# Will this change to a Trainium2 kernel pass its check?

The kernel runs 3 model parts in a row (falcon, hunyuan, whisper) on the 8 cores of one Trainium2 chip. It is written with Tile and Bass and kept as a source tree under src/, which a build step joins into one file. The check builds it, runs it in the instruction-level simulator with the race detector on, and compares the outputs with a reference. The source before the change passes.

## The change

~~~diff
--- a/src/common/memory_map.py
+++ b/src/common/memory_map.py
@@ -1,7 +1,7 @@
 from src.common.types import KB
 SBUF_BYTES = 207 * KB + 512
 PHASES = (
-    "f_ln", "f_att0", "f_att1", "f_up0", "f_down0", "f_up1", "f_down1", "f_end",
+    "f_ln", "f_att0", "f_att1", "f_up0", "f_down0", "f_up1", "f_down1", "f_tail", "f_end",
     "h_qkv", "h_att", "h_out", "h_cq", "h_co", "h_norm", "h_up", "h_down",
     "w_self", "w_cross", "w_mlp",
 )
@@ -22,22 +22,24 @@
     "x2_0": (116.5, 4, "f_att1", "f_down0"), "x2_1": (120.5, 4, "f_att1", "f_end"),
     "xn2": (124.5, 2, "f_att1", "f_up0"), "send2": (126.5, 4, "f_att0", "f_up0"),
     "b_down": (130.5, 2, "f_att1", "f_up0"), "b_o": (196.5, 2, "f_att0", "f_up0"),
-    "w_up0": (132.5, 16, "f_att0", "f_up1"), "w_up1": (0, 16, "f_up0", "f_up1"), "w_down": (16, 32, "f_up0", "f_down1"),
+    "w_up0": (132.5, 16, "f_att0", "f_up1"), "w_up1": (0, 16, "f_up0", "f_up1"), "w_down": (16, 32, "f_up0", "f_tail"),
     "h2_0": (172.5, 16, "f_att1", "f_up0"), "h2_1": (52.5, 16, "f_up0", "f_up1"),
-    "hid_0": (188.5, 8, "f_up0", "f_down0"), "hid_1": (68.5, 8, "f_up1", "f_down1"),
+    "hid_0": (188.5, 8, "f_up0", "f_down0"), "hid_1": (68.5, 8, "f_up1", "f_tail"),
     "stage": (76.5, 16, "f_down0", "f_end"), "parts": (94.5, 16, "f_down0", "f_end"),
-    "rows": (148.5, 16, "f_down0", "f_end"), "sum4": (168.5, 8, "f_down0", "f_end"),
+    "rows": (148.5, 16, "f_down0", "f_end"), "sum4": (168.5, 8, "f_down0", "f_tail"),
 }
 HUNYUAN = {
     "x_lo": (176.5, 11, "f_down0", "h_qkv"), "x_hi": (52.5, 5.5, "f_down1", "h_qkv"), "x_own": (124.5, 2.75, "f_down0", "h_out"),
     "w_q": (48, 3.78125, "f_down1", "h_qkv"), "w_k": (11, 3.78125, "f_down1", "h_qkv"), "w_v": (188.5, 3.78125, "f_down1", "h_qkv"),
     "w_mod01": (127.25, 11, "f_down1", "f_down1"), "w_mod2": (140.75, 5.5, "f_down1", "h_qkv"),
-    "b_qkv": (58, 1.03125, "f_down1", "h_qkv"), "keep": (194, 4.5, "f_down1", "h_down"), "heads": (110.5, 8.09375, "f_down1", "h_att"),
+    "b_qkv": (118.625, 1.03125, "f_down1", "h_qkv"), "keep": (194, 4.5, "f_down1", "h_down"), "heads": (110.5, 8.09375, "f_down1", "h_att"),
     "xh": (0, 11, "f_down1", "h_qkv"), "hT": (16, 16.5, "f_end", "h_qkv"),
-    "zn": (36, 2.75, "f_end", "h_out"), "z": (43.5, 4.125, "f_end", "h_out"), "text": (127.25, 13.5, "h_qkv", "h_out"),
+    "zn": (36, 2.75, "f_end", "h_out"), "z": (43.5, 4.125, "f_end", "h_out"), "text": (127.25, 13.5, "f_tail", "h_out"),
     "pt": (176.5, 13.5, "h_att", "h_att"), "mix": (190, 2.0625, "h_att", "h_att"),
     "Kall": (94.25, 8, "h_qkv", "h_co"), "Vall": (102.25, 5.5625, "h_qkv", "h_co"), "mixg": (78.5, 5.5, "h_qkv", "h_out"),
-    "w_o": (146.25, 30.25, "h_qkv", "h_out"), "w_cq": (0, 30.25, "h_att", "h_cq"), "w_co": (48, 30.25, "h_att", "h_co"),
+    "w_o0": (59, 5.5, "f_tail", "h_out"), "w_o12": (64.5, 11, "f_end", "h_out"), "w_o34": (164.5, 11, "f_end", "h_out"),
+    "w_o5": (38.75, 2.75, "f_end", "h_out"), "w_cq": (0, 30.25, "h_att", "h_cq"),
+    "w_co01": (48, 11, "h_att", "h_co"), "w_co2345": (59, 19.25, "h_cq", "h_co"),
     "keep2": (198.5, 5.125, "h_qkv", "h_down"),
     "mixT": (30.5, 2.0625, "h_out", "h_out"), "u": (33, 3, "h_out", "h_out"),
     "xpT": (113.3125, 4.125, "h_out", "h_up"), "x1T": (117.4375, 4.125, "h_out", "h_co"), "x1b": (121.5625, 2.0625, "h_out", "h_cq"),
--- a/src/common/weights.py
+++ b/src/common/weights.py
@@ -5,11 +5,15 @@
 def by_partition(ap):
     return ap.rearrange("(p t) n -> p t n", p=P)
 class Weight:
-    def __init__(self, L, name, n, cols, per=None, region=None, at=0):
-        self.per = per = per or n
-        self.chunks = [
-            (k, L.sb(name, [P, min(per, n - k), cols], BF16, region or name, at + 2 * cols * k)) for k in range(0, n, per)
-        ]
+    def __init__(self, L, name, n, cols, per=None, region=None):
+        self.L, self.name, self.n, self.cols, self.per, self.chunks = L, name, n, cols, per or n, []
+        for place in region if isinstance(region, list) else [(region or name, None)]:
+            self.place(*place)
+    def place(self, region, count=None):
+        first = self.per * len(self.chunks)
+        for k in [*range(first, self.n, self.per)][:count]:
+            shape = [P, min(self.per, self.n - k), self.cols]
+            self.chunks.append((k, self.L.sb(self.name, shape, BF16, region, 2 * self.cols * (k - first))))
     def __getitem__(self, key):
         rows, k, cols = key
         if isinstance(k, slice):
@@ -18,8 +22,8 @@
         return self.chunks[k // self.per][1][rows, k % self.per, cols]
     def tiles(self):
         return [tile for _, tile in self.chunks]
-    def loads(self, src, **how):
-        return [Load(tile, [(tile[:], src[:, k:k + tile.shape[1], :])], **how) for k, tile in self.chunks]
+    def loads(self, src, first=0, **how):
+        return [Load(tile, [(tile[:], src[:, k:k + tile.shape[1], :])], **how) for k, tile in self.chunks[first:]]
 def row_of(ap):
     return ap.rearrange("(o n) -> o n", o=1)
 def rows_of(ap, width=P):
--- a/src/falcon/mlp.py
+++ b/src/falcon/mlp.py
@@ -116,10 +116,10 @@
     if last:
         guest, enter = L.fill.emit, L.arena.enter
         run_steps(
-            (compute, 0), (guest,), (compute, 1), (guest,), (finish, 0), (pass_on, 0), (compute, 2), (guest,), (finish, 1),
-            (pass_on, 1), (compute, 3), (guest,), (compute, 4), (enter, "f_end"),
+            (compute, 0), (guest,), (compute, 1), (guest,), (enter, "f_tail"), (finish, 0), (pass_on, 0), (compute, 2), (guest,),
+            (finish, 1), (pass_on, 1), (compute, 3), (guest,), (compute, 4), (enter, "f_end"),
             (guest,), (finish, 2, True), (pass_on, 2), (guest,), (finish, 3, True), (pass_on, 3), (finish, 4, True), (pass_on, 4),
-            (collect, 1), (collect, 2), (collect, 4),
+            (guest,), (collect, 1), (collect, 2), (collect, 4),
         )
         L.fill.drain()
     else:
--- a/src/hunyuan/layer.py
+++ b/src/hunyuan/layer.py
@@ -3,7 +3,6 @@
 from src.common.elementwise import add, repeated
 from src.common.exchange import gather, send
 from src.common.ordering import run_steps
-from src.common.stream import Gate
 from src.common.types import ACT, ALU, BF16, F32
 from src.common.vectors import Columns
 from src.hunyuan.attn import alloc_attention, early_max, self_attention
@@ -15,7 +14,7 @@
     alloc_ffn, down_finish, down_matmul, gate_rows, own_gate, prepare_up, residual_rows, split_gate, up_first, up_second,
 )
 from src.hunyuan.output import centre, co_part, o_group, residual_base, spread, turn_mix
-from src.hunyuan.plan import first_section, load_down, load_mod345_up, load_o, second_section, text_section
+from src.hunyuan.plan import first_section, late_section, load_co, load_down, load_mod345_up, load_o, second_section, text_section
 from src.hunyuan.qkv import alloc_heads, alloc_qkv_phase, ln_apply, ln_moments, ln_roots, qk_turn, qkv_matmul, qkv_norm, turn_tiles
 from src.hunyuan.vectors import mod_finish, mod_matvec, silu_cond, turn_head_vectors, turn_vectors
 COLS = [slice(128 * j, 128 * j + 128) for j in range(33)]
@@ -30,7 +29,7 @@
     first_section(L, behind=x.tile(0)[:, 0:1])
     alloc_qkv_phase(L)
     alloc_heads(L)
-    for unit in (begin_mod01, mod01, first_rows, finish_mod01, first_tiles, more_tiles):
+    for unit in (begin_mod01, mod01, first_rows, finish_mod01, first_tiles, more_tiles, last_rows):
         host.fill.add(unit, L)
 def begin_mod01(L):
     silu_cond(L)
@@ -41,6 +40,7 @@
     ln_roots(L, 0)
     turn_head_vectors(L)
 def first_rows(L):
+    text_section(L, behind=L.m01[:])
     for tt in range(4):
         ln_apply(L, tt)
 def finish_mod01(L):
@@ -53,6 +53,8 @@
 def more_tiles(L):
     turn_tiles(L, 2, 3)
     qkv_matmul(L, 0)
+def last_rows(L):
+    load_o(L, behind=L.x.tile(5)[:, 1023:1024])
 def mod2(L):
     mod_matvec(L, "mod2", L.wm2, COLS[0:KT], L.part2[:])
     gather(L, L.m2[:], L.part2[:])
@@ -67,24 +69,22 @@
     L.Vall = L.sb("Vall", [128, 8, 2, 2, E + 1], BF16, "Vall")
     L.mixg = Ring(L, "mixg", [HALF, 8, SL], BF16, 2).all()
     L.exchange.open([L.m2, L.Kall, L.Vall, *L.mixg], 5)
-    text_section(L)
-    load_o(L)
+    late_section(L)
     alloc_attention(L)
     L.kc = L.keep("kc", [128, 2, M_TXT], BF16)
     L.vc = L.keep("vc", [128, 2, 2, E + 1], BF16)
     nc.gpsimd.memset(L.vc[:, :, :, E:E + 1], 1.0)
     nc.gpsimd.memset(L.kc[64:128, :, :], 0.0)
     run_steps(
-        (qkv_norm, L, 0), (qkv_matmul, L, 1), (qkv_norm, L, 1), (qk_turn, L, 0), (qkv_matmul, L, 2), (qkv_norm, L, 2), (qk_turn, L, 1),
-        (ln_moments, L, 1, 0, 3), (qkv_matmul, L, 3), (qkv_norm, L, 3), (qk_turn, L, 2), (ln_moments, L, 1, 3), (ln_roots, L, 1),
-        (qk_turn, L, 3), (ln_apply, L, 4), (ln_apply, L, 5), (turn_tiles, L, 4, 5), (mod2, L), (early_max, L, 0), (qkv_matmul, L, 4),
-        (qkv_norm, L, 4), (qkv_matmul, L, 5), (qkv_norm, L, 5), (qk_turn, L, 4), (early_max, L, 1), (qk_turn, L, 5),
+        (qkv_norm, L, 0), (qkv_matmul, L, 1), (ln_moments, L, 1, 0, 3), (qkv_matmul, L, 2), (qkv_norm, L, 1), (qk_turn, L, 0),
+        (ln_moments, L, 1, 3), (ln_roots, L, 1), (qkv_matmul, L, 3), (qkv_norm, L, 2), (ln_apply, L, 4), (ln_apply, L, 5),
+        (qk_turn, L, 1), (turn_tiles, L, 4, 5), (mod2, L), (qkv_norm, L, 3), (qkv_matmul, L, 4), (qk_turn, L, 2), (qk_turn, L, 3),
+        (qkv_matmul, L, 5), (qkv_norm, L, 4), (early_max, L, 0), (qkv_norm, L, 5), (qk_turn, L, 4), (early_max, L, 1), (qk_turn, L, 5),
     )
     self_attention(L, lambda: keep_warm(L, 3, "pv"), lambda: text_turn(L))
 def output(L):
     nc = L.nc
-    gate = Gate(L.tc, "cross_values")
-    second_section(L, gate)
+    second_section(L)
     nc.scalar.preload_act_table_set("natural_log_exp_and_others")
     L.xpT = L.sb("xpT", [128, KT, OWN], F32, "xpT")
     L.x1T = L.sb("x1T", [128, KT, OWN], F32, "x1T")
@@ -101,7 +101,6 @@
     turn_mix(L, 1)
     text_gain(L)
     text_share(L)
-    gate.open(nc.gpsimd, L.Vall[:])
     for g in range(0, KT, 4):
         o_group(L, g)
 def cross(L):
@@ -116,9 +115,11 @@
     L.exchange.open([L.m345, *L.cAll, L.rall, L.x2tok], 6)
     L.x2T = L.xpT
     alloc_cross(L)
+    load_co(L, behind=L.Vall[:])
+    load_mod345_up(L)
     run_steps(
         (cq_group, L, 0), (add_b_co, L), (cq_group, L, 1), (cq_norm, L, 0), (cq_group, L, 2), (cq_norm, L, 1), (cross_scores, L, 0),
-        (cq_group, L, 3), (cq_norm, L, 2), (cross_scores, L, 1), (cross_turn, L, 0), (load_mod345_up, L, L.Vall[:]), (cross_scores, L, 2),
+        (cq_group, L, 3), (cq_norm, L, 2), (cross_scores, L, 1), (cross_turn, L, 0), (cross_scores, L, 2),
         (cross_values, L, 0), (cq_norm, L, 3), (cross_turn, L, 1), (cross_scores, L, 3), (cross_values, L, 1), (cross_turn, L, 2),
         (keep_warm, L, 2, "mix2"), (turn_mix2, L, 0, 5), (cross_values, L, 2), (cross_turn, L, 3), (co_part, L, 0, 5),
         (cross_values, L, 3), (turn_mix2, L, 5, 8), (mod345, L), (co_part, L, 5, 8), (turn_mix2, L, 8, KT), (keep_warm, L, 1, "var"),
--- a/src/hunyuan/plan.py
+++ b/src/hunyuan/plan.py
@@ -28,9 +28,8 @@
         Load(L.memx, [(L.memx[:], by_tile(L.ins["mem"]))]),
         Load(L.wckv, [(L.wckv[:, i, :, :], by_partition(L.ins[n])) for i, n in enumerate(("w_ck", "w_cv"))]),
     ]
-def square(L, name, rows=by_tile):
-    w = Weight(L, name, KT, D, per=2)
-    return w, w.loads(rows(L.ins[name]))
+def square(L, name, region=None):
+    return Weight(L, name, KT, D, per=2, region=region)
 def late_vectors(L):
     ins = L.ins
     L.late_rows = Rows(L.cols, L.keep("late_rows", [83, 128], BF16), tuple(COLUMNS))
@@ -55,19 +54,26 @@
     L.stream.section("hunyuan_first", [
         cond_row(L), m01, [w_q, w_v], [*mod01_bias(L), *head_vectors(L)], m2, [w_k, *qkv_bias(L)],
     ], behind=behind)
-def text_section(L):
-    L.stream.section("hunyuan_text", [text(L), late_vectors(L)])
-def load_o(L):
-    L.wo, loads = square(L, "w_o", by_partition)
-    L.stream.plain("hunyuan_o", loads)
-def second_section(L, gate):
-    L.wcq, cq = square(L, "w_cq")
-    L.wco, co = square(L, "w_co")
-    L.stream.section("hunyuan_second", [cq, co[:4], gate, co[4:]])
-def load_mod345_up(L, behind):
+def text_section(L, behind):
+    L.wo = square(L, "w_o", [("w_o0", 1)])
+    L.stream.section("hunyuan_text", [text(L), L.wo.loads(by_partition(L.ins["w_o"]))], behind=behind)
+def load_o(L, behind):
+    L.wo.place("w_o12", 2)
+    L.wo.place("w_o34", 2)
+    L.wo.place("w_o5")
+    L.stream.plain("hunyuan_o", L.wo.loads(by_partition(L.ins["w_o"]), 1), behind)
+def late_section(L):
+    L.stream.section("hunyuan_late", [late_vectors(L)])
+def second_section(L):
+    L.wcq, L.wco = square(L, "w_cq"), square(L, "w_co", [("w_co01", 2)])
+    L.stream.section("hunyuan_second", [L.wcq.loads(by_tile(L.ins["w_cq"])), L.wco.loads(by_tile(L.ins["w_co"]))])
+def load_co(L, behind):
+    L.wco.place("w_co2345")
+    L.stream.plain("hunyuan_co", L.wco.loads(by_tile(L.ins["w_co"]), 2), behind)
+def load_mod345_up(L):
     L.wm345, m345 = w_mod(L, 3 * D, 3 * D, "w_mod345")
     L.wup = Weight(L, "w_up", KT, HID, per=3)
-    L.stream.plain("w_mod345", [*m345, *L.wup.loads(by_tile(L.ins["w_up"]))], behind)
+    L.stream.plain("w_mod345", [*m345, *L.wup.loads(by_tile(L.ins["w_up"]))])
 def load_down(L, behind):
     L.wdn = Weight(L, "w_down", HT, D, per=2)
     L.stream.plain("hunyuan_down", L.wdn.loads(by_tile(L.ins["w_down"])), behind)
~~~

## Review

In src/common/memory_map.py the diff moves w_o and b_qkv to new places, splits w_co on its old bytes, lets text begin earlier on its old bytes, and adds a phase f_tail. This look asks which tiles hold those bytes in which phases, and how the map turns a place into a tile.

~~~text
$ cat -n src/common/memory_map.py | sed -n '1,80p'
1	from src.common.types import KB
2	SBUF_BYTES = 207 * KB + 512
3	PHASES = (
4	    "f_ln", "f_att0", "f_att1", "f_up0", "f_down0", "f_up1", "f_down1", "f_end",
5	    "h_qkv", "h_att", "h_out", "h_cq", "h_co", "h_norm", "h_up", "h_down",
6	    "w_self", "w_cross", "w_mlp",
7	)
8	class Region:
9	    def __init__(self, lo, size, first, last):
10	        self.lo, self.size, self.used = int(lo), int(size), 0
11	        self.first, self.last = PHASES.index(first), PHASES.index(last)
12	def regions_of(layer, table):
13	    return {f"{layer}.{name}": Region(lo * KB, size * KB, first, last) for name, (lo, size, first, last) in table.items()}
14	FALCON = {
15	    "w_q": (0, 8, "f_ln", "f_att1"), "w_k": (8, 8, "f_ln", "f_att1"), "w_v": (16, 8, "f_ln", "f_att1"),
16	    "qk": (24, 8, "f_ln", "f_att1"), "v": (32, 4.5, "f_ln", "f_att1"), "alibi": (36.5, 16, "f_ln", "f_att1"),
17	    "w_o": (52.5, 64, "f_ln", "f_att1"),
18	    "early": (116.5, 32, "f_ln", "f_ln"),
19	    "neg": (148.5, 12, "f_ln", "f_att1"), "weights": (160.5, 6, "f_ln", "f_att1"), "wT": (166.5, 6, "f_ln", "f_att1"),
20	    "hag01": (172.5, 16, "f_ln", "f_att0"), "hag2": (188.5, 8, "f_ln", "f_att1"),
21	    "ln": (196.5, 2, "f_ln", "f_ln"), "keep": (198.5, 7.5, "f_ln", "f_end"),
22	    "x2_0": (116.5, 4, "f_att1", "f_down0"), "x2_1": (120.5, 4, "f_att1", "f_end"),
23	    "xn2": (124.5, 2, "f_att1", "f_up0"), "send2": (126.5, 4, "f_att0", "f_up0"),
24	    "b_down": (130.5, 2, "f_att1", "f_up0"), "b_o": (196.5, 2, "f_att0", "f_up0"),
25	    "w_up0": (132.5, 16, "f_att0", "f_up1"), "w_up1": (0, 16, "f_up0", "f_up1"), "w_down": (16, 32, "f_up0", "f_down1"),
26	    "h2_0": (172.5, 16, "f_att1", "f_up0"), "h2_1": (52.5, 16, "f_up0", "f_up1"),
27	    "hid_0": (188.5, 8, "f_up0", "f_down0"), "hid_1": (68.5, 8, "f_up1", "f_down1"),
28	    "stage": (76.5, 16, "f_down0", "f_end"), "parts": (94.5, 16, "f_down0", "f_end"),
29	    "rows": (148.5, 16, "f_down0", "f_end"), "sum4": (168.5, 8, "f_down0", "f_end"),
30	}
31	HUNYUAN = {
32	    "x_lo": (176.5, 11, "f_down0", "h_qkv"), "x_hi": (52.5, 5.5, "f_down1", "h_qkv"), "x_own": (124.5, 2.75, "f_down0", "h_out"),
33	    "w_q": (48, 3.78125, "f_down1", "h_qkv"), "w_k": (11, 3.78125, "f_down1", "h_qkv"), "w_v": (188.5, 3.78125, "f_down1", "h_qkv"),
34	    "w_mod01": (127.25, 11, "f_down1", "f_down1"), "w_mod2": (140.75, 5.5, "f_down1", "h_qkv"),
35	    "b_qkv": (58, 1.03125, "f_down1", "h_qkv"), "keep": (194, 4.5, "f_down1", "h_down"), "heads": (110.5, 8.09375, "f_down1", "h_att"),
36	    "xh": (0, 11, "f_down1", "h_qkv"), "hT": (16, 16.5, "f_end", "h_qkv"),
37	    "zn": (36, 2.75, "f_end", "h_out"), "z": (43.5, 4.125, "f_end", "h_out"), "text": (127.25, 13.5, "h_qkv", "h_out"),
38	    "pt": (176.5, 13.5, "h_att", "h_att"), "mix": (190, 2.0625, "h_att", "h_att"),
39	    "Kall": (94.25, 8, "h_qkv", "h_co"), "Vall": (102.25, 5.5625, "h_qkv", "h_co"), "mixg": (78.5, 5.5, "h_qkv", "h_out"),
40	    "w_o": (146.25, 30.25, "h_qkv", "h_out"), "w_cq": (0, 30.25, "h_att", "h_cq"), "w_co": (48, 30.25, "h_att", "h_co"),
41	    "keep2": (198.5, 5.125, "h_qkv", "h_down"),
42	    "mixT": (30.5, 2.0625, "h_out", "h_out"), "u": (33, 3, "h_out", "h_out"),
43	    "xpT": (113.3125, 4.125, "h_out", "h_up"), "x1T": (117.4375, 4.125, "h_out", "h_co"), "x1b": (121.5625, 2.0625, "h_out", "h_cq"),
44	    "cross": (30.5, 17.4375, "h_cq", "h_norm"), "w_mod345": (127.25, 16.5, "h_cq", "h_co"), "w_up": (146.25, 16.5, "h_cq", "h_up"),
45	    "qc": (78.5, 3, "h_cq", "h_co"), "cT": (81.5, 2.0625, "h_cq", "h_norm"), "x2rows": (83.5625, 2.75, "h_cq", "h_up"),
46	    "rall": (86.3125, 3, "h_cq", "h_up"), "x2tok": (89.3125, 2.0625, "h_cq", "h_down"), "cAll": (176.5, 16.5, "h_cq", "h_up"),
47	    "gate": (0, 5.5, "h_co", "h_norm"), "w_down": (5.5, 16.5, "h_norm", "h_down"), "hid": (22, 9, "h_up", "h_down"),
48	    "part": (31, 8.25, "h_down", "h_down"), "u3": (39.25, 4.5, "h_up", "h_up"), "xb": (45.5, 2.0625, "h_up", "h_up"),
49	    "t4": (39.25, 5.5, "h_down", "h_down"), "o": (44.75, 0.75, "h_down", "h_down"),
50	    "recv": (48, 16.5, "h_up", "h_down"), "outg": (64.5, 13.75, "h_up", "h_down"),
51	}
52	WHISPER = {
53	    "x": (162.75, 2.75, "h_up", "w_self"), "rows": (165.5, 4, "h_up", "w_mlp"),
54	    "w_k": (91.5, 6.25, "h_up", "w_self"), "w_v": (97.75, 6.25, "h_up", "w_self"), "w_q": (104, 6.25, "h_up", "w_self"),
55	    "gb_a": (110.25, 2.5, "h_up", "w_self"), "gb_cm": (142.5, 2.5, "h_up", "w_self"), "w_o": (138.75, 3.75, "h_up", "w_self"),
56	    "w_ck": (117.5, 6.25, "h_up", "w_cross"), "mem": (123.75, 15, "h_up", "w_cross"),
57	    "w_cq": (146.25, 6.25, "h_down", "w_cross"), "w_cv": (152.5, 6.25, "h_down", "w_cross"), "w_co": (158.75, 3.75, "h_down", "w_cross"),
58	    "w_up": (176.5, 12.5, "h_down", "w_mlp"), "w_down": (48, 12.5, "w_self", "w_mlp"),
59	    "memT": (0, 15, "w_self", "w_cross"), "Vaug": (15, 7.5, "w_self", "w_cross"), "KTp": (22.5, 4.5, "w_self", "w_cross"),
60	    "act_self": (78.5, 8.25, "h_down", "w_self"),
61	    "rec": (27, 15.75, "w_self", "w_mlp"), "act": (60.5, 18, "w_self", "w_mlp"), "act2": (78.5, 3.5, "w_cross", "w_mlp"),
62	    "pT": (189, 5.75, "w_cross", "w_cross"),
63	    "const": (169.5, 2.5, "h_up", "w_mlp"), "keep": (194.75, 3, "w_self", "w_mlp"),
64	}
65	PROGRAM = {"const": (206, 1.5, "f_ln", "w_mlp")}
66	REGIONS = {
67	    **regions_of("falcon", FALCON), **regions_of("hunyuan", HUNYUAN), **regions_of("whisper", WHISPER), **regions_of("program", PROGRAM),
68	}
69	PSUM = {
70	    "falcon": {"acc": (0, 1), "s": (2, 3, 4), "pt": (5, 6), "o": (7,), "mlp": (0, 2, 1, 3), "sum": (7, 6), "warm": (7,)},
71	    "hunyuan": {
72	        "cond": (5,), "mod01": (6,), "heads": (7,), "mod2": (7,), "warm": (7,),
73	        "ln": (0, 1, 2), "qk": (3, 4), "v": (5, 6), "turn": (7,),
74	        "early_max": ((4, 6, 7), (0, 1, 2)), "late_max": ((3, 5, 4), (0, 1, 5)), "max": (0, 1), "scores": (2, 4), "row": (7,), "pv": (6,),
75	        "text": (0, 1), "text_kv": (4, 5), "late_vectors": (6,), "residual": (1, 2), "mix": (3,), "text_gain": (6,), "o": (0, 1, 2),
76	        "cq": (0, 1), "rms": (2,), "cross": (3, 4, 7, 3, 0, 1, 4, 7), "turn_p": (5,), "cross_pv": (6,), "mix2": (2,),
77	        "co": (0, 1, 7), "mod345": (3,), "mean": (3,), "gate": (5, 6, 5), "var": (4,), "bias_up": (7,),
78	        "up": (0, 1, 2, 3, 4, 5), "rows": (6, 7), "down": ((0, 1, 2), (3, 4, 5)), "sum": (0,),
79	    },
80	    "whisper": {"k0": (0,), "k1": (1,), "k2": (2,), "t0": (3,), "S0": (4,), "S0a": (4,), "S0b": (5,), "S1": (6,), "S1a": (6,), "S1b": (7,)},
~~~

The map answers who shares the bytes: on the printed phases, falcon sum4 (168.5 to 176.5) meets w_o34 (164.5 to 175.5), and it now ends at f_tail instead of f_end. The text tile follows w_mod01 at 127.25. This look at src/common/arena.py asks what entering a phase does to a tile that is still used, and what waits a reused place gets.

~~~text
$ cat -n src/common/arena.py | sed -n '1,80p'
1	from src.common.memory_map import PHASES, REGIONS, check_map
2	from src.common.types import KB, P, bytes_of
3	BANK_BYTES = 2048
4	class Arena:
5	    def __init__(self, tc, stack):
6	        check_map()
7	        self.sbuf = stack.enter_context(tc.sbuf_pool(name="arena", bufs=1))
8	        self.psum = stack.enter_context(tc.psum_pool(name="banks", bufs=1))
9	        self.serial = 0
10	        self.enter(PHASES[0])
11	    def enter(self, first, last=None):
12	        self.now = PHASES.index(first), PHASES.index(last or first)
13	    def unique(self, name):
14	        self.serial += 1
15	        return f"{name}_{self.serial}"
16	    def tile(self, name, shape, dtype, region, at=0):
17	        r, need = REGIONS[region], bytes_of(shape, dtype)
18	        assert at % 32 == 0 and at + need <= r.size, f"{name}: {at} + {need} bytes do not fit into {region} ({r.size})"
19	        assert r.first <= self.now[1] and self.now[0] <= r.last, f"{name}: {region} does not live in {PHASES[self.now[0]]}"
20	        r.used = max(r.used, at + need)
21	        return self.sbuf.tile(shape, dtype, name=self.unique(name), offset=r.lo + at)
22	    def bank(self, name, shape, dtype, bank):
23	        assert shape[0] <= P and BANK_BYTES * bank + bytes_of(shape, dtype) <= 8 * BANK_BYTES, (name, shape, bank)
24	        return self.psum.tile(shape, dtype, name=self.unique(name), offset=BANK_BYTES * bank)
25	    def close(self):
26	        slack = {name: (r.size, r.used) for name, r in REGIONS.items() if r.size - r.used >= KB}
27	        assert not slack, f"(bytes, used): {slack}"
28	class Shelf:
29	    def __init__(self, L, *regions):
30	        self.L, self.used = L, dict.fromkeys(regions, 0)
31	    def take(self, size):
32	        region = next((r for r, used in self.used.items() if used + size <= self.L.size_of(r)), None)
33	        assert region, f"no {size} bytes left in {self.used}"
34	        at, self.used[region] = self.used[region], self.used[region] + size
35	        return region, at
36	    def tile(self, name, shape, dtype):
37	        return self.L.sb(name, shape, dtype, *self.take(bytes_of(shape, dtype)))
38	    def ring(self, name, shape, dtype, n):
39	        return Ring(self.L, name, shape, dtype, n, *self.take(n * bytes_of(shape, dtype)))
40	class Ring:
41	    def __init__(self, L, name, shape, dtype, n, region=None, at=0):
42	        self.L, self.name, self.shape, self.dtype = L, name, shape, dtype
43	        self.n, self.region, self.at, self.turn = n, region or name, at, 0
44	    def next(self):
45	        at, self.turn = self.at + self.turn % self.n * bytes_of(self.shape, self.dtype), self.turn + 1
46	        return self.L.sb(self.name, self.shape, self.dtype, self.region, at)
47	    def all(self):
48	        return [self.next() for _ in range(self.n)]
49	class BankRing:
50	    def __init__(self, L, use, shape, dtype):
51	        self.L, self.use, self.shape, self.dtype, self.turn = L, use, shape, dtype, 0
52	    def next(self):
53	        i, self.turn = self.turn % len(self.L.banks(self.use)), self.turn + 1
54	        return self.L.bank(self.use, self.shape, self.dtype, i)
~~~

The arena lines show that entering a phase only sets the pair that tile() asserts against, and tiles are placed by offset in one pool. Since tile() asserts a region's phases when a tile is allocated, falcon's mlp decides whether sum4, hid_1 and w_down are used after their new last phase. Where in src/falcon/mlp.py are they allocated, read and written relative to compute, finish and collect?

~~~text
$ cat -n src/falcon/mlp.py | sed -n '52,131p'
52	        self.at = 2 * N_CORES * lo
53	        self.parts = L.sb("parts", [P, N_CORES, width], BF16, "parts", self.at)
54	        self.rows, self.cols = rows, slice(rows_lo, rows_lo + width)
55	def down_block(L, block):
56	    width, hid = block.width, L.hid[block.c]
57	    stage = L.sb("stage", [P, 2, CT, width], BF16, "stage", block.at)
58	    tokens = lambda f, i: hid[f][:].rearrange("p (r i) -> p i r", i=CT)[:, i, :]
59	    cols = lambda f: L.w_down[:, f, :].rearrange("p (h n) -> p h n", h=2)[:, :, block.lo:block.lo + width]
60	    steps = []
61	    for i, bank in enumerate(L.mlp_banks):
62	        ps = bank[:, :2 * width].rearrange("p (h n) -> p h n", h=2)
63	        empty = lambda i=i, ps=ps: L.nc.scalar.copy(stage[:, :, i, :], ps)
64	        steps.append(Step(bank, ps, [(tokens(f, i), cols(f)) for f in range(FT)], empty, [stage] if i == CT - 1 else []))
65	    L.pipelines.run("down", steps, [*hid, *L.w_down.tiles()])
66	    return stage
67	def send_partials(L, block, stage):
68	    batch = Batch(L)
69	    for h in range(2):
70	        batch.send(block.parts[64 * h:64 * h + 64], stage[:, h], counted=True, rearrange="R (S a) i f -> S (a i) R f")
71	    batch.wait([block.parts[:]])
72	def finish_block(L, block, on_pe=False):
73	    width, parts, out = block.width, block.parts, block.rows[:, 0, block.cols]
74	    residual = L.x2[block.c][:].rearrange("p n f -> p (n f)")[:, block.lo:block.lo + width]
75	    if on_pe:
76	        how = {"bank": L.bank("sum", [P, width], F32, block.slot % 2)[:]}
77	    else:
78	        how = {"scratch": L.sb("sum4", [P, 4, width], F32, "sum4", 4 * KB * (block.slot % 2))[:]}
79	    L.exchange.beside_signals(finish_sums(L, out, parts, residual, **how))
80	def store_rows(L, rows, c, lo):
81	    out = L.out[c * CTOK:(c + 1) * CTOK, :].rearrange("(t r a) (h n) -> h t a r n", t=CT, r=N_CORES, h=2)
82	    for h in range(2):
83	        for t in range(CT):
84	            p0 = 64 * h + SHARE * t
85	            L.nc.sync.dma_start(out=out[h, t, :, :, lo:lo + rows.shape[2]], in_=rows[p0:p0 + SHARE])
86	def blocks_of(L, c):
87	    stores = [(HB, HB), (HB,), (HB // 2, HB // 2)] if c == CHUNKS - 1 else [(HB, HB), (HB, HB)]
88	    blocks, store_after, lo = [], {}, 0
89	    for widths in stores:
90	        store_lo = lo
91	        rows = L.sb("rows", [P, N_CORES, sum(widths)], BF16, "rows", 2 * N_CORES * lo)
92	        for width in widths:
93	            blocks.append(Block(L, c, lo, width, len(blocks), rows, lo - store_lo))
94	            lo += width
95	        store_after[len(blocks) - 1] = (rows, store_lo)
96	    return blocks, store_after
97	def down_chunk(L, c):
98	    last = c == CHUNKS - 1
99	    blocks, store_after = blocks_of(L, c)
100	    end = len(blocks) - 1
101	    batch_ends = (2, end) if last else (end,)
102	    L.hand_over.reserve(c, len(batch_ends))
103	    L.exchange.open([b.parts for b in blocks] + [b.rows for b in blocks], len(blocks) + len(store_after), counted=True)
104	    def pass_on(n):
105	        L.hand_over.send(c, blocks[n].rows[:, 0, blocks[n].cols], blocks[n].lo, blocks[n].width)
106	        if n in batch_ends:
107	            L.hand_over.finish(c)
108	    def collect(n):
109	        rows, lo = store_after[n]
110	        slot = lambda r: rows[:, r, :]
111	        to_rank_0(L, slot, slot(0), [rows[:, 1:, :]], lambda: store_rows(L, rows, c, lo), in_place=True)
112	    def compute(n):
113	        send_partials(L, blocks[n], down_block(L, blocks[n]))
114	    def finish(n, on_pe=False):
115	        finish_block(L, blocks[n], on_pe)
116	    if last:
117	        guest, enter = L.fill.emit, L.arena.enter
118	        run_steps(
119	            (compute, 0), (guest,), (compute, 1), (guest,), (finish, 0), (pass_on, 0), (compute, 2), (guest,), (finish, 1),
120	            (pass_on, 1), (compute, 3), (guest,), (compute, 4), (enter, "f_end"),
121	            (guest,), (finish, 2, True), (pass_on, 2), (guest,), (finish, 3, True), (pass_on, 3), (finish, 4, True), (pass_on, 4),
122	            (collect, 1), (collect, 2), (collect, 4),
123	        )
124	        L.fill.drain()
125	    else:
126	        for n in range(end + 1):
127	            compute(n)
128	            finish(n)
129	            if n:
130	                pass_on(n - 1)
131	            if n - 1 in store_after:
~~~

The mlp lines answer sum4: src/falcon/mlp.py line 78 allocates it only without on_pe, which finish 0 and 1 are, both before f_end; compute 4 also precedes f_end. The seventh guest runs last_rows ahead of collect 1. The diff guards loads through L.stream with behind, so what does src/common/stream.py do with behind, which queue issues the loads, and what did Gate hold?

~~~text
$ cat -n src/common/stream.py | sed -n '1,80p'
1	from src.common.ordering import hold_until, start_after
2	RING = 16
3	class Load:
4	    def __init__(self, tile, dmas, queue="sync", piece=None):
5	        self.tile, self.dmas, self.queue, self.how = tile, dmas, queue, {"max_dma_last_dim": piece} if piece else {}
6	    def start(self, nc):
7	        for out, in_ in self.dmas:
8	            yield getattr(nc, self.queue).dma_start(out=out, in_=in_, **self.how)
9	class Gate:
10	    def __init__(self, tc, name):
11	        self.sem = tc.alloc_semaphore("gate_" + name)
12	    def emit(self, nc):
13	        nc.sync.wait_ge(self.sem, 1)
14	    def open(self, engine, ap):
15	        hold_until(engine, ap).then_inc(self.sem, 1)
16	class ActFirst:
17	    def __init__(self, tc):
18	        self.sem = tc.alloc_semaphore("act_first")
19	    def emit(self, nc):
20	        nc.scalar.sem_inc(self.sem, 1)
21	        nc.sync.wait_ge(self.sem, 1)
22	class Stream:
23	    def __init__(self, tc):
24	        self.tc, self.nc = tc, tc.nc
25	        self.sems = [tc.alloc_semaphore(f"stream{i}") for i in range(RING)]
26	        self.turn, self.loaded = 0, set()
27	    def take_sem(self):
28	        sem, self.turn = self.sems[self.turn % RING], self.turn + 1
29	        return sem
30	    def section(self, name, items, after=None, behind=None):
31	        if behind is not None:
32	            hold_until(self.nc.sync, behind)
33	        groups = [(item, self.take_sem() if isinstance(item, list) else None) for item in items]
34	        assert sum(sem is not None for _, sem in groups) <= RING, name
35	        done = {
36	            (sem, 16 * sum(len(load.dmas) for load in item)): list({id(load.tile): load.tile for load in item}.values())
37	            for item, sem in groups if sem is not None
38	        }
39	        with self.nc.named_scope("load_" + name), self.tc.tile_critical(name="load_" + name, done=done) as section:
40	            for item, sem in groups:
41	                if sem is None:
42	                    item.emit(self.nc)
43	                    continue
44	                for load in item:
45	                    for dma in self.start(load):
46	                        dma.then_inc(sem, 16)
47	        if after is not None:
48	            start_after(self.tc, section, after, "a section of loads between two exchanges")
49	    def plain(self, name, loads, behind=None):
50	        with self.nc.named_scope("load_" + name):
51	            if behind is not None:
52	                hold_until(self.nc.sync, behind)
53	            for load in loads:
54	                for _ in self.start(load):
55	                    pass
56	    def start(self, load):
57	        self.loaded |= {in_.tensor.name for _, in_ in load.dmas}
58	        return load.start(self.nc)
59	    def close(self, ins):
60	        missing = {name for name, ap in ins.items() if ap[:].tensor.name not in self.loaded}
61	        assert not missing, f"never loaded: {sorted(missing)}"
~~~

The stream lines show that behind calls hold_until on nc.sync ahead of the loads, that sections use a ring of 16 semaphores with done counts, and that Gate held sync inside the critical section. This grep asks where hold_until, start_after, the hand-over that fills x, late_rows and L.m01 are defined and used across src.

~~~text
$ grep -rnE 'def (hold_until|start_after|run_steps|late_columns)|class (HandOver|Columns|Rows|Batch|Exchange)|hand_over|x\.tile\(|\.m01\b|late_rows|stream\.(section|plain)|def (qkv_matmul|qkv_norm|qk_turn|early_max|mod_matvec|ln_moments)|Kall\[|turn_vectors' src
src/hunyuan/cross.py:37:    send(L, L.Kall[0:E], L.kc[0:E], repeat="R p h k -> S p R h k")
src/hunyuan/cross.py:87:            contract(nc, s[:, k, :], [(L.qc[0:E, h, :], L.Kall[0:E, h // 2, h % 2, :])])
src/hunyuan/layer.py:20:from src.hunyuan.vectors import mod_finish, mod_matvec, silu_cond, turn_head_vectors, turn_vectors
src/hunyuan/layer.py:27:    L.m01, L.part01, L.mod01 = L.keep("m01", [128, 8, 22]), L.keep("part01", [128, 22]), L.keep("mod01", [128, 22])
src/hunyuan/layer.py:29:    L.exchange.reserve([L.m01])
src/hunyuan/layer.py:30:    first_section(L, behind=x.tile(0)[:, 0:1])
src/hunyuan/layer.py:40:    gather(L, L.m01[:], L.part01[:])
src/hunyuan/layer.py:47:    mod_finish(L, L.m01[:], L.mod01[:], L.b01[:])
src/hunyuan/layer.py:96:    turn_vectors(L)
src/hunyuan/attn.py:53:def early_max(L, n):
src/hunyuan/plan.py:36:    L.late_rows = Rows(L.cols, L.keep("late_rows", [83, 128], BF16), tuple(COLUMNS))
src/hunyuan/plan.py:39:    return [L.late_rows.load(ins, {"b_mod": rows_of(ins["b_mod"][2 * D:])}), Load(L.bckv, spread)]
src/hunyuan/plan.py:55:    L.stream.section("hunyuan_first", [
src/hunyuan/plan.py:59:    L.stream.section("hunyuan_text", [text(L), late_vectors(L)])
src/hunyuan/plan.py:62:    L.stream.plain("hunyuan_o", loads)
src/hunyuan/plan.py:66:    L.stream.section("hunyuan_second", [cq, co[:4], gate, co[4:]])
src/hunyuan/plan.py:70:    L.stream.plain("w_mod345", [*m345, *L.wup.loads(by_tile(L.ins["w_up"]))], behind)
src/hunyuan/plan.py:73:    L.stream.plain("hunyuan_down", L.wdn.loads(by_tile(L.ins["w_down"])), behind)
src/hunyuan/vectors.py:23:def mod_matvec(L, which, pieces, cols, part):
src/hunyuan/vectors.py:44:def turn_vectors(L):
src/hunyuan/vectors.py:45:    L.late_rows.turn(L, L.bank("late_vectors", [128, 96], BF16))
src/hunyuan/qkv.py:34:def ln_moments(L, group, first=0, last=4):
src/hunyuan/qkv.py:38:            L.nc.vector.bn_stats(L.st[tt][:, 6 * i:6 * i + 6], L.x.tile(tt)[:, slice(*parts[i])])
src/hunyuan/qkv.py:50:    normalise(L.nc, L.xn[tt][:], L.x.tile(tt), st[:, 24:25], st[:, 26:27])
src/hunyuan/qkv.py:61:def qkv_matmul(L, tt):
src/hunyuan/qkv.py:69:def qkv_norm(L, tt):
src/hunyuan/qkv.py:77:def qk_turn(L, tt):
src/whisper/plan.py:48:    L.stream.section("whisper_first", [
src/whisper/plan.py:56:    L.stream.section("whisper_e1", [mem_tiles(L, 5, piece=PIECE), head_weight(L, "w_cq", piece=PIECE)], L.passed["e1"])
src/whisper/plan.py:58:    L.stream.section("whisper_norm_c", [head_weight(L, "w_cv"), [*up_weight(L), *out_weight(L, "w_co")]], L.passed["norm_c"])
src/whisper/plan.py:60:    L.stream.section("whisper_maxima", [down_weight(L)], L.passed["maxima"])
src/common/handover.py:4:class RowsHandOver:
src/common/handover.py:34:class ColumnsHandOver:
src/common/vectors.py:5:class Columns:
src/common/vectors.py:13:class Rows:
src/common/exchange.py:4:class Exchange:
src/common/exchange.py:31:class Batch:
src/common/ordering.py:8:def start_after(tc, inst, before, reason):
src/common/ordering.py:13:def hold_until(engine, ap):
src/common/ordering.py:15:def run_steps(*steps):
(56 lines in all)
~~~

The grep places hold_until and start_after at lines 13 and 8 of src/common/ordering.py and the qkv steps at lines 61, 69 and 77 of src/hunyuan/qkv.py; lines 38 and 50 of that file read x tiles. The diff reorders those steps: qkv_matmul 1 now precedes qkv_norm 1 by another matmul. Which banks and tiles do matmul, norm and turn take per tt, and what releases them?

~~~text
$ cat -n src/hunyuan/qkv.py | sed -n '10,89p'
10	    (range(4, 6), [(0, 512), (1024, D), (512, 768), (768, 1024)]),
11	)
12	def alloc_qkv_phase(L):
13	    L.xn, L.acc, L.qk_z, L.qk_roots = {}, {}, {}, {}
14	    L.ln_stats = [L.keep("ln_stats", [P, len(tts), 27]) for tts, _ in GROUPS]
15	    L.st = {tt: stats[:, i, :] for stats, (tts, _) in zip(L.ln_stats, GROUPS) for i, tt in enumerate(tts)}
16	    L.xh = Ring(L, "xh", [P, D], BF16, 4)
17	    L.z = Ring(L, "z", [P, 4, E], F32, 3)
18	    L.zn = Ring(L, "zn", [P, 4, E], BF16, 4)
19	    L.squares = L.kept.ring("squares", [P, E], BF16, 2)
20	    L.square_sums = L.kept.ring("square_sums", [P, 4], F32, 4)
21	    L.ln_banks = BankRing(L, "ln", [P, 1024], BF16)
22	    L.qk_banks = BankRing(L, "qk", [P, 2, SL], F32)
23	    L.v_banks = BankRing(L, "v", [P, SL], F32)
24	    L.turn_banks = BankRing(L, "turn", [P, 4, P], BF16)
25	def alloc_heads(L):
26	    nc, heads = L.nc, Shelf(L, "heads")
27	    L.qT, L.kT = heads.tile("qT", [P, 2, T], BF16), heads.tile("kT", [P, 2, T], BF16)
28	    L.V = heads.tile("V", [P, NT, 2, E + 1], BF16)
29	    nc.gpsimd.memset(L.qT[64:128, :, :], 0.0)
30	    nc.gpsimd.memset(L.kT[64:128, :, :], 0.0)
31	    nc.gpsimd.memset(L.kT[96:97, :, :], 1.0)
32	    nc.gpsimd.memset(L.V[:, :, :, E:E + 1], 1.0)
33	@scoped
34	def ln_moments(L, group, first=0, last=4):
35	    tts, parts = GROUPS[group]
36	    for i in range(first, last):
37	        for tt in tts:
38	            L.nc.vector.bn_stats(L.st[tt][:, 6 * i:6 * i + 6], L.x.tile(tt)[:, slice(*parts[i])])
39	    if last == len(parts):
40	        for tt in tts:
41	            L.nc.vector.bn_aggr(L.st[tt][:, 24:26], L.st[tt][:, 0:24])
42	@scoped
43	def ln_roots(L, group):
44	    stats = L.ln_stats[group]
45	    rsqrt(L.nc, stats[:, :, 26], stats[:, :, 25], L.eps)
46	@scoped
47	def ln_apply(L, tt):
48	    st = L.st[tt]
49	    L.xn[tt] = L.xh.next()
50	    normalise(L.nc, L.xn[tt][:], L.x.tile(tt), st[:, 24:25], st[:, 26:27])
51	@scoped
52	def turn_tiles(L, *tts):
53	    width = P * len(tts)
54	    view = lambda bank: bank[:, 0:4 * width].rearrange("p (k c) -> p k c", c=width)
55	    groups = [(view(L.ln_banks.next()), act, range(k, min(k + 4, KT))) for k, act in ((0, False), (4, True), (8, False))]
56	    turn_groups(L, groups, lambda k: [L.xn[tt][:, k::KT] for tt in tts])
57	    cols = slice(P * tts[0], P * tts[0] + width)
58	    scale, shift = (lambda k: L.mod01[:, KT + k:KT + k + 1]), (lambda k: L.mod01[:, k:k + 1])
59	    scale_groups(L, groups, lambda k: L.hT[:, k, cols], scale, shift)
60	@scoped
61	def qkv_matmul(L, tt):
62	    nc = L.nc
63	    qk, v = L.acc[tt] = L.qk_banks.next(), L.v_banks.next()
64	    for k in range(KT):
65	        h = L.hT[:, k, P * tt:P * tt + P]
66	        accumulate(nc, [(qk[:, i, :], h, L.wqkv[i][:, k, :], i == 0 and k == 0, k == KT - 1) for i in range(2)])
67	        contract(nc, v[:], [(h, L.wqkv[2][:, k, :])], opens=k == 0, closes=k == KT - 1)
68	@scoped
69	def qkv_norm(L, tt):
70	    nc, (qk, v) = L.nc, L.acc[tt]
71	    z = L.qk_z[tt] = L.z.next()
72	    by_head = lambda ap: ap.rearrange("p (a e) -> p a e", e=E)
73	    add(nc, z[:], qk[:].rearrange("p a (h e) -> p (a h) e", e=E), by_head(L.bqkv[:, 0:2 * SL]))
74	    add(nc, L.V[:, tt, :, 0:E], by_head(v[:]), by_head(L.bqkv[:, 2 * SL:3 * SL]))
75	    L.qk_roots[tt] = head_roots(L, z[:], L.squares, L.square_sums)
76	@scoped
77	def qk_turn(L, tt):
78	    nc, bank, zn = L.nc, L.turn_banks.next(), L.zn.next()
79	    scale_heads(nc.vector, zn[:], L.qk_z[tt][:], L.qk_roots[tt])
80	    turn_blocks(L, bank[0:E], [zn[:, i, :] for i in range(4)])
81	    cols = slice(P * tt, P * tt + P)
82	    nc.scalar.copy(L.qT[0:E, :, cols], bank[0:E, 0:2, :])
83	    nc.scalar.activation(L.kT[0:E, :, cols], bank[0:E, 2:4, :], ACT.Copy, scale=L.gk[:, 0:1])
~~~

The qkv lines show two qk banks and two v banks rotating: tt 5 falls on index 1 of each, which are banks 4 and 6 in the printed PSUM map, and norm 5 reads them at lines 73 and 74. The diff puts early_max 0 between matmul 5 and norm 5. Which banks does src/hunyuan/attn.py lines 52 onward take for early_max 0, and who reads them?

~~~text
$ cat -n src/hunyuan/attn.py | sed -n '14,80p'
14	    L.score_banks = BankRing(L, "scores", [P, 2, NB], F32)
15	    L.pt = Ring(L, "pt", [P, NT, Q], BF16, 3)
16	    L.mix = Ring(L, "mix", [P, 3, SL], BF16, 2)
17	    L.neg = L.kept.ring("neg", [P, 3, 2], F32, 4)
18	    L.neg_bf = L.kept.ring("neg_bf", [P, 3], BF16, 4)
19	    L.rec = L.kept.ring("rec", [P, 3], F32, 2)
20	    mixes = [L.mix.next() for _ in range(2)]
21	    L.units = [Unit(L, half, head, mixes[half]) for half in range(2) for head in range(2)]
22	def maxima(L, n, part, i, bank=None):
23	    u, cut = L.units[n], 512 if n < 2 else 384
24	    keys = slice(cut, T) if part else slice(0, cut)
25	    bank = bank or L.max_banks.next()
26	    scores = bank[:, 0:keys.stop - keys.start]
27	    q0 = Q * u.half + P * i
28	    contract(L.nc, scores, [(L.qT[:, u.head, q0:q0 + P], L.kT[:, u.head, keys])])
29	    negated_max(L.nc, u.neg[:, i, part:part + 1], scores)
30	def max_row(L, n):
31	    nc, u, row, neg = L.nc, L.units[n], L.bank("row", [P, Q], F32), L.neg_bf.next()
32	    nc.vector.tensor_tensor(neg[:], u.neg[:, :, 0], u.neg[:, :, 1], ALU.min)
33	    for i in range(3):
34	        contract(nc, row[96:97, P * i:P * i + P], [(neg[:, i:i + 1], L.ident[:])])
35	    nc.scalar.copy(L.qT[96:97, u.head, Q * u.half:Q * u.half + Q], row[96:97, :])
36	def exp_scores(L, n, k):
37	    u, bank = L.units[n], L.score_banks.next()
38	    if k == 0:
39	        u.pt = L.pt.next()
40	    for j in range(2):
41	        keys = slice(P * (2 * k + j), P * (2 * k + j) + P)
42	        contract(L.nc, bank[:, j, 0:Q], [(L.kT[:, u.head, keys], L.qT[:, u.head, Q * u.half:Q * u.half + Q])])
43	    L.nc.scalar.activation(u.pt[:, 2 * k:2 * k + 2, :], bank[:, :, 0:Q], ACT.Exp)
44	def weigh_values(L, n, i):
45	    u = L.units[n]
46	    if i == 0:
47	        u.pv = L.bank("pv", [P, 3, E + 1], F32)
48	    contract(L.nc, u.pv[:, i, :], [(u.pt[:, k, P * i:P * i + P], L.V[:, k, u.head, :]) for k in range(NT)])
49	    if i == 2:
50	        cols = slice(E * u.head, E * u.head + E)
51	        divide_by_sum(L.nc, u.mix[:, :, cols], u.pv[:, :, 0:E], u.pv[:, :, E], L.rec.next()[:])
52	@scoped
53	def early_max(L, n):
54	    for i in range(3):
55	        maxima(L, n, 0, i, L.bank("early_max", [P, NB], F32, (n, i)))
56	@scoped
57	def self_attention(L, second, last):
58	    def E_(n, k):
59	        exp_scores(L, n, k)
60	    def V(n, i):
61	        weigh_values(L, n, i)
62	    def M(n, part, i):
63	        maxima(L, n, part, i)
64	    def R(n):
65	        max_row(L, n)
66	    def X(half):
67	        heads_to_tokens(L, L.mixg[half][:], L.units[2 * half].mix[:], alone=half == 1)
68	    for n in range(2):
69	        for i in range(3):
70	            maxima(L, n, 1, i, L.bank("late_max", [P, NB], F32, (n, i)))
71	        if n == 0:
72	            second()
73	            R(0)
74	    run_steps(
75	        (E_, 0, 0), (R, 1), (M, 2, 0, 0), (E_, 0, 1), (M, 2, 1, 0), (M, 2, 0, 1), (E_, 0, 2), (M, 2, 1, 1), (M, 2, 0, 2),
76	        (E_, 1, 0), (M, 2, 1, 2), (V, 0, 0), (R, 2), (M, 3, 0, 0), (E_, 1, 1), (V, 0, 1), (M, 3, 1, 0), (M, 3, 0, 1),
77	        (E_, 1, 2), (M, 3, 1, 1), (V, 0, 2), (M, 3, 0, 2), (E_, 2, 0), (M, 3, 1, 2), (V, 1, 0), (R, 3),
78	        (E_, 2, 1), (V, 1, 1), (E_, 2, 2), (V, 1, 2), (X, 0),
79	        (E_, 3, 0), (V, 2, 0), (E_, 3, 1), (V, 2, 1), (E_, 3, 2), (last,), (V, 2, 2), (V, 3, 0), (V, 3, 1), (V, 3, 2), (X, 1),
80	    )
~~~

The attn lines answer that early_max n=0, i=0 takes bank 4 and i=1 bank 6, while tt 5's qk and v sit there until norm 5; early_max is ahead of norm 5 in the changed list. Open is what Tile does with a new tile on the offset of one still to be read. Which files in docs treat overlap, release and a cycle of waits?

~~~text
$ grep -rnE '[Dd]eadlock|overlap|after (it was |being )?release|released|implicit(ly)? release|last (use|access|reader)' docs
(library or docs, not printed)
~~~

The grep pointed to docs/trainium-docs/programming-models/02-tile.md, lines 48 to 62: tiles given offsets may overlap, the first write of a tile waits for earlier-written tiles on its bytes, and some patterns stop the compile with a detected deadlock. What do those lines say of an older tile read after a newer overlapping one is written, in full?

~~~text
$ grep -rnE '^(`pool.tile\(\.\.\., offset|- An instruction that reads one tile|- .*(overwritten|Deadlock|written later|written earlier)|.*reads? .*tile.*(after|later).*(bytes|offset))' docs/trainium-docs/programming-models/02-tile.md
(library or docs, not printed)
~~~

The same grep hit gives lines 48 to 62 of docs/trainium-docs/programming-models/02-tile.md as the place where tiles with offsets are described. Which waits and which errors does Tile give there when tt 5's bank is written again by early_max 0 before norm 5 reads it?

~~~text
$ cat -n docs/trainium-docs/programming-models/02-tile.md | sed -n '44,72p'
(library or docs, not printed)
~~~

Line 48 of 02-tile.md answers that a first write waits for the last use of earlier tiles on its bytes, and line 206 that, under manual_schedule, the build ends in a deadlock where an instruction wants a pool slot that nothing but a later instruction of its own engine gives free. Whether a cycle forms depends on the engines of add and negated_max and on who fixes the order. What do run_steps, manual_schedule, priority, add and negated_max say?

~~~text
$ grep -rnE 'manual_schedule|priority|def (add|negated_max|repeated|hold_until)\b|tensor_reduce|reduce_max|ALU\.add\)|run_steps\(\*|TileContext|negate=' src
src/hunyuan/output.py:51:        L.nc.vector.scalar_tensor_tensor(L.cT[:, half, :, :], every, -1.0 / D, L.x2T[:, :, ts], ALU.mult, ALU.add)
src/hunyuan/layer.py:49:    L.nc.vector.tensor_scalar(scale, scale, 1.0, None, ALU.add)
src/hunyuan/mlp.py:61:        nc.vector.tensor_reduce(L.bup[:], L.bps[:], AXIS.X, ALU.add)
src/hunyuan/vectors.py:18:    nc.vector.tensor_scalar(t[:], t[:], 0.5, 0.5, ALU.mult, ALU.add)
src/hunyuan/vectors.py:31:    nc.vector.tensor_reduce(part, ps[:], AXIS.X, ALU.add)
src/hunyuan/vectors.py:34:    nc.vector.tensor_reduce(dst, every.rearrange("p r t -> p t r"), AXIS.X, ALU.add)
src/hunyuan/vectors.py:47:    L.nc.vector.tensor_scalar(scale, scale, 1.0, None, ALU.add)
src/whisper/cross_attn.py:35:            nc.vector.tensor_reduce(mloc[:, h:h + 1], S[s][0:T, :, 0:384], AXIS.XY, ALU.max)
src/whisper/constants.py:21:    nc.vector.tensor_scalar(keep[:], keep[:], 1.0, None, ALU.add)
src/whisper/constants.py:46:    nc.vector.tensor_scalar(L.alpha[:], L.beta[:], -1.0, 1.0, ALU.mult, ALU.add)
src/whisper/constants.py:50:    nc.vector.scalar_tensor_tensor(out, lo, L.alpha[0:n, :], out, ALU.mult, ALU.add)
src/common/elementwise.py:2:def add(nc, out, a, b):
src/common/elementwise.py:3:    return nc.vector.tensor_tensor(out, a, b, ALU.add)
src/common/elementwise.py:8:def repeated(col, n):
src/common/program.py:23:        stack.enter_context(tc.manual_schedule())
src/common/softmax.py:3:def negated_max(nc, out, scores, axes=AXIS.X):
src/common/softmax.py:4:    return nc.vector.tensor_reduce(out, scores, axes, ALU.max, negate=True)
src/common/norms.py:21:    return nc.vector.tensor_scalar(out, in_, scale, shift, ALU.mult, ALU.add)
src/common/ordering.py:13:def hold_until(engine, ap):
src/common/ordering.py:15:def run_steps(*steps):
src/common/ordering.py:21:    def add(self, fn, *args):
src/falcon/weave.py:42:    def add(self, name, generator, rank):
src/falcon/attention.py:35:            nc.vector.tensor_tensor_reduce(
src/falcon/oproj.py:54:    nc.vector.scalar_tensor_tensor(out=var[:], in0=m[:, 2:3], scalar=m[:, 2:3], in1=m[:, 1:2], op0=ALU.mult, op1=ALU.add)
~~~

The grep answers that add (src/common/elementwise.py line 3) and negated_max (src/common/softmax.py line 4) both run on nc.vector, and that src/common/program.py line 23 enters manual_schedule. The x tile 5 hold and the ring of semaphores remain open. Does run_steps in src/common/ordering.py emit steps in the listed order, and what does hold_until issue?

~~~text
$ cat -n src/common/ordering.py | sed -n '1,40p'
1	from concourse import mybir
2	def scoped(fn):
3	    def run(L, *args, **kw):
4	        tag = "_".join([fn.__name__, *(str(a) for a in args if isinstance(a, (int, str)))])
5	        with L.nc.named_scope(tag):
6	            return fn(L, *args, **kw)
7	    return run
8	def start_after(tc, inst, before, reason):
9	    info = mybir.DependencyInfo(mybir.DependencyClass.Sync, mybir.DependencyReason.DATA)
10	    tc.add_manual_dep(inst, before.ins.name, info, reason=reason)
11	def apart(tc, inst, other, reason):
12	    tc.declare_no_dep(inst.ins, getattr(other, "ins", other), reason=reason)
13	def hold_until(engine, ap):
14	    return engine.keepalive_nop([engine.lower_ap(ap)])
15	def run_steps(*steps):
16	    for fn, *args in steps:
17	        fn(*args)
18	class Fill:
19	    def __init__(self):
20	        self.units = []
21	    def add(self, fn, *args):
22	        self.units.append((fn, args))
23	    def emit(self, n=1):
24	        for _ in range(min(n, len(self.units))):
25	            fn, args = self.units.pop(0)
26	            fn(*args)
27	    def drain(self):
28	        self.emit(len(self.units))
~~~

The ordering lines answer that run_steps calls the steps in the listed order and that hold_until issues a keepalive_nop with the address on the engine. The bank 4 hazard is therefore worked through to a cycle. The x tile 5 hold, the ring of 16 stream semaphores and the waits of w_co after Gate was removed stay open. Does the build refuse the changed kernel because of that cycle?

## Verdict

1. The change moves w_o and b_qkv to new places, loads w_o earlier, and reorders the qkv steps in src/hunyuan/layer.py. 2. Memory: sum4 is allocated at src/falcon/mlp.py line 78 for finish 0 and 1, both before f_end. By the map, b_qkv (118.625 to 119.65625) lies between heads and x2_1, and w_o12 follows hid_1, last read by compute 4. No conflict was found on these lines. 3. PSUM: qkv_matmul 5 takes index 1 of the two-bank rings (qkv.py line 63), so qk is in bank 4 and v in bank 6 until qkv_norm 5 reads them (lines 73 and 74). Before, early_max 0 stood ahead of matmul 4 and 5, and banks 4 and 6 had been read by norm 3. 4. Now early_max 0 stands between matmul 5 and norm 5, and attn.py line 55 takes banks 4, 6 and 7. Its first matmul must wait for the last use of tt 5's qk, the add of norm 5. 5. That add and negated_max are both on nc.vector; program.py line 23 sets manual_schedule, and run_steps keeps the order. So negated_max precedes the add, waits for the matmul, and the matmul waits for the add: a cycle. 6. Open: the sync hold on x tile 5, the semaphore ring, and w_co's loads without Gate. The cycle weighs most, and the build likely refuses the kernel as a deadlock.

Forecast: deadlock.

## The check

~~~text
tile_stack_falcon_hunyuan_whisper.py: 49 modules, 2976 lines
E   concourse.bass_interp.DeadlockException: Deadlock detected!
E   Tile hunyuan_early_max_548_6949 (needed by I-6950, InstMatmult from src/common/matmul.py:4) is waiting for a slot of tag 'offset=8192 bytes=2048 bufs=1 align_bytes=32' of pool 'banks' (bufs=1); all of that tag's slots are held by hunyuan_qk_540_6898.
E   If the tiles on a line above must be live at the same time, raise bufs= for their tag or give some of them another tag.
E   If tiles on the same bytes must be live at the same time, give one of them other bytes, for example with offset= or a larger ring window.
Core 0 deadlocked waiting for tile slot hunyuan_early_max_548_6949 (space=PSUM, bytes=262144, tag=Some("offset=8192 bytes=2048 bufs=1 align_bytes=32_banks_100")) in I-6950
(cores stuck: [0]; every core's waits and its program are in check.log)
1 failed
~~~

## Finding the cause

The check shows that early_max 0's bank 4 tile (offset 8192, first matmul I-6950) waits for a slot held by tile hunyuan_qk_540, as the trace held likely. The diff puts the order in src/hunyuan/layer.py. What stands in the changed file around the run_steps of attention, and are the lines of this order as the diff printed them?

~~~text
$ cat -n src/hunyuan/layer.py | sed -n '60,104p'
60	    gather(L, L.m2[:], L.part2[:])
61	def mod345(L):
62	    mod_matvec(L, "mod345", L.wm345, COLS, L.part345[:])
63	    gather(L, L.m345[:], L.part345[:])
64	def add_b_co(L):
65	    add(L.nc, L.x1T[:], L.x1T[:], repeated(L.cols("b_co", 0, KT), OWN))
66	def attention(L):
67	    nc = L.nc
68	    L.Kall = L.sb("Kall", [128, 8, 2, M_TXT], BF16, "Kall")
69	    L.Vall = L.sb("Vall", [128, 8, 2, 2, E + 1], BF16, "Vall")
70	    L.mixg = Ring(L, "mixg", [HALF, 8, SL], BF16, 2).all()
71	    L.exchange.open([L.m2, L.Kall, L.Vall, *L.mixg], 5)
72	    late_section(L)
73	    alloc_attention(L)
74	    L.kc = L.keep("kc", [128, 2, M_TXT], BF16)
75	    L.vc = L.keep("vc", [128, 2, 2, E + 1], BF16)
76	    nc.gpsimd.memset(L.vc[:, :, :, E:E + 1], 1.0)
77	    nc.gpsimd.memset(L.kc[64:128, :, :], 0.0)
78	    run_steps(
79	        (qkv_norm, L, 0), (qkv_matmul, L, 1), (ln_moments, L, 1, 0, 3), (qkv_matmul, L, 2), (qkv_norm, L, 1), (qk_turn, L, 0),
80	        (ln_moments, L, 1, 3), (ln_roots, L, 1), (qkv_matmul, L, 3), (qkv_norm, L, 2), (ln_apply, L, 4), (ln_apply, L, 5),
81	        (qk_turn, L, 1), (turn_tiles, L, 4, 5), (mod2, L), (qkv_norm, L, 3), (qkv_matmul, L, 4), (qk_turn, L, 2), (qk_turn, L, 3),
82	        (qkv_matmul, L, 5), (qkv_norm, L, 4), (early_max, L, 0), (qkv_norm, L, 5), (qk_turn, L, 4), (early_max, L, 1), (qk_turn, L, 5),
83	    )
84	    self_attention(L, lambda: keep_warm(L, 3, "pv"), lambda: text_turn(L))
85	def output(L):
86	    nc = L.nc
87	    second_section(L)
88	    nc.scalar.preload_act_table_set("natural_log_exp_and_others")
89	    L.xpT = L.sb("xpT", [128, KT, OWN], F32, "xpT")
90	    L.x1T = L.sb("x1T", [128, KT, OWN], F32, "x1T")
91	    L.x1b = L.sb("x1b", [128, KT, OWN], BF16, "x1b")
92	    L.mixT = L.sb("mixT", [128, KT, OWN], BF16, "mixT")
93	    L.u = Ring(L, "u", [128, 4, OWN], F32, 2)
94	    for i in range(2):
95	        text_kv(L, i)
96	    turn_vectors(L)
97	    mod_finish(L, L.m2[:], L.modT[:, 0:KT], L.cols("b_mod", 0, KT))
98	    residual_base(L)
99	    turn_mix(L, 0)
100	    keep_warm(L, 3)
101	    turn_mix(L, 1)
102	    text_gain(L)
103	    text_share(L)
104	    for g in range(0, KT, 4):
~~~

The check's printed excerpt names one stuck wait, and the change still has its loads and holds unexamined. Which waits does check.log list for the tiles of qk_540, the early_max tile and other engines in the stuck build, and does it name a second slot wait besides bank 4?

~~~text
$ grep -rnE 'waiting for|held by|is waiting|I-6950|hunyuan_qk_540|early_max_548' check.log
2:Core 0, ins I-6951, InstTensorReduce from src/common/softmax.py:4 deadlocked waiting for instruction I-6950, InstMatmult from src/common/matmul.py:4 to complete in instruction I-6951
3:Core 0, ins I-6953, InstMatmult from src/common/matmul.py:4 deadlocked waiting for instruction I-6950, InstMatmult from src/common/matmul.py:4 to start in instruction I-6953
4:Core 0, ins I-6954, InstTensorReduce from src/common/softmax.py:4 deadlocked waiting for instruction I-6953, InstMatmult from src/common/matmul.py:4 to complete in instruction I-6954
5:Core 0, ins I-6954, InstTensorReduce from src/common/softmax.py:4 deadlocked waiting for instruction I-6951, InstTensorReduce from src/common/softmax.py:4 to start in instruction I-6954
6:Core 0, ins I-6956, InstMatmult from src/common/matmul.py:4 deadlocked waiting for instruction I-6953, InstMatmult from src/common/matmul.py:4 to start in instruction I-6956
7:Core 0, ins I-6957, InstTensorReduce from src/common/softmax.py:4 deadlocked waiting for instruction I-6956, InstMatmult from src/common/matmul.py:4 to complete in instruction I-6957
8:Core 0, ins I-6957, InstTensorReduce from src/common/softmax.py:4 deadlocked waiting for instruction I-6954, InstTensorReduce from src/common/softmax.py:4 to start in instruction I-6957
9:Core 0, ins I-6960, InstTensorTensor from src/common/elementwise.py:3 deadlocked waiting for instruction I-6957, InstTensorReduce from src/common/softmax.py:4 to start in instruction I-6960
10:Core 0, ins I-6961, InstTensorTensor from src/common/elementwise.py:3 deadlocked waiting for instruction I-6960, InstTensorTensor from src/common/elementwise.py:3 to start in instruction I-6961
11:Core 0, ins I-6964, InstActivation from src/common/norms.py:36 deadlocked waiting for instruction I-6960, InstTensorTensor from src/common/elementwise.py:3 to complete in instruction I-6964
12:Core 0, ins I-6966, InstActivation from src/common/norms.py:36 deadlocked waiting for instruction I-6960, InstTensorTensor from src/common/elementwise.py:3 to complete in instruction I-6966
13:Core 0, ins I-6966, InstActivation from src/common/norms.py:36 deadlocked waiting for instruction I-6964, InstActivation from src/common/norms.py:36 to start in instruction I-6966
14:Core 0, ins I-6968, InstActivation from src/common/norms.py:36 deadlocked waiting for instruction I-6960, InstTensorTensor from src/common/elementwise.py:3 to complete in instruction I-6968
15:Core 0, ins I-6968, InstActivation from src/common/norms.py:36 deadlocked waiting for instruction I-6964, InstActivation from src/common/norms.py:36 to start in instruction I-6968
16:Core 0, ins I-6968, InstActivation from src/common/norms.py:36 deadlocked waiting for instruction I-6966, InstActivation from src/common/norms.py:36 to start in instruction I-6968
17:Core 0, ins I-6970, InstActivation from src/common/norms.py:36 deadlocked waiting for instruction I-6960, InstTensorTensor from src/common/elementwise.py:3 to complete in instruction I-6970
[cut]
~~~

The listing answers that line 82 of src/hunyuan/layer.py holds the order as the diff printed it. The 16 lines printed of check.log show the waits behind I-6950: I-6951 waits for I-6950, I-6960 (add, elementwise.py line 3) waits for I-6957 to start. They show no second tile slot, though the listing is cut. Does the kernel pass once norm 5 stands ahead of early_max 0?

The message names a tile of early_max, whose matmul I-6950 waits for the slot at offset 8192 (bank 4), held by hunyuan_qk_540. That qk is likely tt 5's: qkv.py line 63 gives it index 1 of the two-bank ring, bank 4, and v bank 6. Line 82 of src/hunyuan/layer.py, written by the change, calls qkv_matmul 5, qkv_norm 4, early_max 0, then qkv_norm 5. In check.log, the max I-6951 waits for I-6950, I-6954 and I-6957 wait for the max before each to start, and the add I-6960 of elementwise.py line 3 waits for I-6957 to start. That add is likely norm 5's read of qk, which frees bank 4 for I-6950, so the circle closes. Before the change, early_max 0 stood ahead of qkv_matmul 4 and 5.

~~~diff
--- a/src/hunyuan/layer.py
+++ b/src/hunyuan/layer.py
@@ -79,7 +79,7 @@
         (qkv_norm, L, 0), (qkv_matmul, L, 1), (ln_moments, L, 1, 0, 3), (qkv_matmul, L, 2), (qkv_norm, L, 1), (qk_turn, L, 0),
         (ln_moments, L, 1, 3), (ln_roots, L, 1), (qkv_matmul, L, 3), (qkv_norm, L, 2), (ln_apply, L, 4), (ln_apply, L, 5),
         (qk_turn, L, 1), (turn_tiles, L, 4, 5), (mod2, L), (qkv_norm, L, 3), (qkv_matmul, L, 4), (qk_turn, L, 2), (qk_turn, L, 3),
-        (qkv_matmul, L, 5), (qkv_norm, L, 4), (early_max, L, 0), (qkv_norm, L, 5), (qk_turn, L, 4), (early_max, L, 1), (qk_turn, L, 5),
+        (qkv_matmul, L, 5), (qkv_norm, L, 4), (qkv_norm, L, 5), (early_max, L, 0), (qk_turn, L, 4), (early_max, L, 1), (qk_turn, L, 5),
     )
     self_attention(L, lambda: keep_warm(L, 3, "pv"), lambda: text_turn(L))
 def output(L):
~~~

With norm 5 ahead of early_max 0, banks 4 and 6 have had their last read before early_max 0 writes them, so the build likely completes. The kernel likely passes, with the early w_o loads and the semaphore ring still unproven.

~~~text
tile_stack_falcon_hunyuan_whisper.py: 49 modules, 2976 lines
Relative error of output 0 in the simulator: 4.727e-03
Relative error of output 1 in the simulator: 5.481e-03
Relative error of output 2 in the simulator: 7.037e-03
1 passed
~~~

## Why

In src/hunyuan/layer.py the change put early_max 0 between qkv_matmul 5 and qkv_norm 5. Matmul 5 takes bank 4 for qk and bank 6 for v; early_max 0 takes banks 4, 6 and 7. The scheduler refused the build: early_max's matmul I-6950 waited for the slot at offset 8192, bank 4, held by hunyuan_qk_540. The vector-engine max I-6951 waited for I-6950, and the add I-6960, likely the norm 5 read that would free this slot, stood behind the maxima. Exchanging only norm 5 and early_max 0 made the check pass. The runs do not isolate bank 4 from bank 6: the message names offset 8192, while the same order also put early_max on v's bank 6.

In these runs, early_max 0 between matmul 5 and norm 5 failed, while early_max 0 after that norm held.

Read before the verdict: src/common/memory_map.py:1-80, src/common/arena.py:1-80, src/falcon/mlp.py:52-131, src/common/stream.py:1-80, src/hunyuan/qkv.py:10-89, src/hunyuan/attn.py:14-80, docs/trainium-docs/programming-models/02-tile.md:44-72, src/common/ordering.py:1-40.
